# Will this change to a Trainium2 kernel pass its check?

The kernel runs 4 model parts in a row (deberta, fastc, griffin, zamba) on the 8 cores of one Trainium2 chip. It is written with Tile and Bass and kept as a source tree under src/, which a build step joins into one file. The check builds it, runs it in the instruction-level simulator with the race detector on, and compares the outputs with a reference. The source before the change passes.

## The change

~~~diff
--- a/src/common/stream.py
+++ b/src/common/stream.py
@@ -7,8 +7,8 @@
     (17, 3, ()), (20, 3, ()), (23, 2, ()), (25, 2, ()), (0, 2, (0,)), (2, 2, (1,)),
     (4, 3, (1, 2)), (7, 3, (2, 3)), (10, 1, (3,)), (11, 2, (4,)), (13, 2, (4, 5)), (15, 2, (5,)),
     (17, 2, (6,)), (19, 2, (6, 7)), (21, 2, (7,)), (23, 3, (8, 9)), (0, 3, (10, 11)), (3, 3, (11, 12)),
-    (6, 2, (12, 13)), (8, 2, (13,)), (10, 2, (14, 15)), (12, 3, (15, 16)), (15, 3, (17, 18)), (18, 2, (18, 19)),
-    (20, 2, (19, 20)),
+    (6, 2, (12, 13)), (8, 2, (13,)), (10, 2, (14, 15)), (12, 4, (15, 16, 17)), (16, 4, (17, 18, 19)), (20, 2, (19, 20)),
+    (22, 2, (20, 21)),
 )
 def ring(nc, tc, arena):
     put = lambda n, first, units: arena.put(f"load{n}", [P, units * UNIT], BF16, WEIGHTS[0] + first * UNIT * 2)
--- a/src/zamba/enter.py
+++ b/src/zamba/enter.py
@@ -1,7 +1,7 @@
 from concourse import mybir
 from src.common import clock, stream
 from src.zamba.config import BLOCKS, EPS, GET, HEADS, IN, K, PUT, T, TAPS
-from src.zamba.plan import W_U, W_Z
+from src.zamba.plan import U_COLS, W_U, W_Z
 ACT, ALU, AXIS = mybir.ActivationFunctionType, mybir.AluOpType, mybir.AxisListType
 ORDER = (PUT, GET, 0, 1, 2, 3)
 def squares(g, yt):
@@ -70,7 +70,7 @@
         if n == 0:
             w = z.w_dt[:, k, :]
         elif n <= BLOCKS:
-            at = k % 4 * 768 + ORDER[n - 1] * 128
+            at = k % 4 * U_COLS + ORDER[n - 1] * 128
             w = slots[k // 4][:, at : at + 128]
         else:
             at = k % 4 * 512 + (n - 1 - BLOCKS) * 128
--- a/src/zamba/load.py
+++ b/src/zamba/load.py
@@ -5,7 +5,7 @@
 from src.common.arena import P
 from src.common.stream import rows
 from src.zamba.config import BLOCKS, GET, HEADS, K, PUT, TAPS, V
-from src.zamba.plan import G_A, G_O, NCOLS, TAP, W_U, W_Z
+from src.zamba.plan import G_A, G_O, NCOLS, TAP, U_COLS, W_U, W_Z
 ACT, ALU = mybir.ActivationFunctionType, mybir.AluOpType
 def run(g):
     z, pid = g.zamba, g.c.pid
@@ -56,10 +56,10 @@
         dve.tensor_tensor(z.w_dt[:], z.raw_dt[:, 0:K, :], z.raw_dt[:, K:, :], ALU.add).then_inc(joined, 1)
 def join(g, n):
     nc, z, w = g.nc, g.zamba, stream.slot(g, n)
-    width, half = (512, n - W_Z) if n < W_U else (768, n - W_U)
+    width, half = (512, n - W_Z) if n < W_U else (U_COLS, n - W_U)
     scaled_b = g.sem.act[0]
     scaled_a, joined = g.sem.dve[:2]
-    done = {(scaled_a, 4): [], (scaled_b, 4): [], (joined, 4): [w[:], z.cols[:]]}
+    done = {(scaled_a, 4): [], (scaled_b, 4): [], (joined, 4 if n < W_U else 6): [w[:], z.cols[:]]}
     with g.tc.tile_critical(name=f"za_join{n}", done=done):
         for k in range(4):
             part = lambda i: w[:, (i * 4 + k) * width : (i * 4 + k + 1) * width]
@@ -69,4 +69,10 @@
             nc.vector.wait_ge(scaled_a, k + 1)
             nc.vector.wait_ge(scaled_b, k + 1)
             nc.vector.tensor_tensor(part(0), part(0), part(1), ALU.add).then_inc(joined, 1)
+        if n >= W_U:
+            cols = w[:, 0 : 4 * U_COLS].rearrange("p (k n) -> p k n", k=4)
+            for e in range(2):
+                nc.vector.wait_ge(joined, 4 + e)
+                src = cols[:, :, bass.ds(g.c.pid // 4 * P + (512 + 256 * e), P)]
+                nc.vector.tensor_copy(cols[:, :, 512 + P * e : 640 + P * e], src).then_inc(joined, 1)
 
--- a/src/zamba/plan.py
+++ b/src/zamba/plan.py
@@ -3,6 +3,7 @@
 from src.common.stream import rows
 from src.zamba.config import BLOCKS, COLS, HEADS, K, T, TAPS, V
 G_A, G_O, TAP = 0, 16, 20
+U_COLS = 1024
 NCOLS = TAP + TAPS * BLOCKS
 W_Z, W_U, W_O = 25, 27, 29
 NEXT = 31
@@ -60,9 +61,8 @@
         out[W_U + h] = []
         for i in range(2):
             part = rows(w("u"), i * K + 4 * h, i * K + 4 * h + 4)
-            first = i * 4 * 768
-            out[W_U + h] += [(first, part[:, :, bass.ds(pid * 512, 512)], 0, 768)]
-            out[W_U + h] += [(first + 512 + P * e, part[:, :, bass.ds(pid // 4 * P + (V + 256 * e), P)], 0, 768) for e in range(2)]
+            first = i * 4 * U_COLS
+            out[W_U + h] += [(first, part[:, :, bass.ds(pid * 512, 512)], 0, U_COLS), (first + 512, part[:, :, V:], 0, U_COLS)]
         out[W_O + h] = [(0, rows(w("o"), 2 * h, 2 * h + 2))]
     return out
 
~~~

## Review

The change moves stream units, widens the U slots to 1024 columns and adds vector copies. What does src/common/stream.py set for the ring: slots, units and waits?

~~~text
$ cat -n src/common/stream.py | sed -n '1,80p'
1	from types import SimpleNamespace
2	from src.common.arena import BF16, P, WEIGHTS, recut
3	UNIT = 2048
4	TURNS = 8
5	PLACES = (
6	    (0, 2, ()), (2, 3, ()), (5, 3, ()), (8, 3, ()), (11, 3, ()), (14, 3, ()),
7	    (17, 3, ()), (20, 3, ()), (23, 2, ()), (25, 2, ()), (0, 2, (0,)), (2, 2, (1,)),
8	    (4, 3, (1, 2)), (7, 3, (2, 3)), (10, 1, (3,)), (11, 2, (4,)), (13, 2, (4, 5)), (15, 2, (5,)),
9	    (17, 2, (6,)), (19, 2, (6, 7)), (21, 2, (7,)), (23, 3, (8, 9)), (0, 3, (10, 11)), (3, 3, (11, 12)),
10	    (6, 2, (12, 13)), (8, 2, (13,)), (10, 2, (14, 15)), (12, 3, (15, 16)), (15, 3, (17, 18)), (18, 2, (18, 19)),
11	    (20, 2, (19, 20)),
12	)
13	def ring(nc, tc, arena):
14	    put = lambda n, first, units: arena.put(f"load{n}", [P, units * UNIT], BF16, WEIGHTS[0] + first * UNIT * 2)
15	    return SimpleNamespace(
16	        slots=[put(n, first, units) for n, (first, units, _) in enumerate(PLACES)],
17	        landed=[tc.alloc_semaphore(f"landed{i}") for i in range(TURNS)],
18	        freed=[tc.alloc_semaphore(f"freed{i}") for i in range(TURNS)],
19	        calm=tc.alloc_semaphore("calm"),
20	    )
21	def slot(g, n):
22	    return g.ring.slots[n]
23	def feed(g, first, last, calm=0):
24	    for n in range(first, last + 1):
25	        load(g, n, g.loads[n], calm)
26	def free(g, n, reader):
27	    reader.then_inc(g.ring.freed[n % TURNS], 1)
28	def arrived(g, first):
29	    first.then_inc(g.ring.calm, 1)
30	def load(g, n, pieces, calm):
31	    sp, tensor = g.nc.sync, slot(g, n)
32	    landed = g.ring.landed[n % TURNS]
33	    with g.tc.tile_critical(name=f"load{n}", done={(landed, 16 * len(pieces)): [tensor[:]]}):
34	        if calm:
35	            sp.wait_ge(g.ring.calm, calm)
36	        for m in PLACES[n][2]:
37	            sp.wait_ge(g.ring.freed[m % TURNS], m // TURNS + 1)
38	        for first, view, *rest in pieces:
39	            lane, step = (*rest, 0)[:2] if rest else (0, view.shape[-1])
40	            lanes, runs = view.shape[0], [[step, view.shape[1]]] if len(view.shape) == 3 else []
41	            if runs and not step:
42	                lanes, runs = lanes * view.shape[1], []
43	            out = tensor[lane : lane + lanes, first : first + 1]
44	            sp.dma_start(out=recut(out, [out.ap[0], *runs, [1, view.shape[-1]]]), in_=view).then_inc(landed, 16)
45	def rows(w, lo, hi):
46	    return w[lo * P : hi * P, :].rearrange("(k p) n -> p k n", p=P)
47	def cols(w, at, n):
48	    return w[:, at : at + n].rearrange("(k p) n -> p k n", p=P)
49	def rows_inner(w):
50	    return w[:, :].rearrange("(p k) n -> p k n", p=P)
51	def bring(g, name, sem, queue, items):
52	    done = {(sem, 16 * len(items)): list({out.tensor.name: g.arena.whole(out) for out, _ in items}.values())}
53	    with g.tc.tile_critical(name=name, done=done):
54	        for out, view in items:
55	            queue.dma_start(out=out, in_=view).then_inc(sem, 16)
~~~

The ring frees by freed[n % 8] and places by hand; new loads 27 to 30 cover units 12-15, 16-19, 20-21 and 22-23 and wait for 15-17, 17-19, 19-20 and 20-21. How does src/zamba/load.py scale and join halves, and what does g.c.pid serve there?

~~~text
$ cat -n src/zamba/load.py | sed -n '1,80p'
1	import concourse.bass as bass
2	import numpy as np
3	from concourse import mybir
4	from src.common import stream, vectors
5	from src.common.arena import P
6	from src.common.stream import rows
7	from src.zamba.config import BLOCKS, GET, HEADS, K, PUT, TAPS, V
8	from src.zamba.plan import G_A, G_O, NCOLS, TAP, W_U, W_Z
9	ACT, ALU = mybir.ActivationFunctionType, mybir.AluOpType
10	def run(g):
11	    z, pid = g.zamba, g.c.pid
12	    w = lambda n: g.ins["zamba_" + n]
13	    items = [(z.rows[at : at + k, :], w(n)[:].rearrange("(k p) -> k p", p=P)) for at, n, k in ((G_A, "g_a", 2 * K), (G_O, "g_o", HEADS))]
14	    val = w("taps")[:, bass.ds(pid * 512, 512)].rearrange("j (b p) -> b j p", p=P)
15	    items += [(z.rows[TAP + 4 * b : TAP + 4 * b + TAPS, :], val[b]) for b in range(HEADS)]
16	    for e, b in enumerate((PUT, GET)):
17	        items += [(z.rows[TAP + 4 * b : TAP + 4 * b + TAPS, :], w("taps")[:, bass.ds(pid // 4 * P + (V + 256 * e), P)])]
18	    items += [(z.skip[:], w("skip")[:].unsqueeze(0).partition_broadcast(P))]
19	    items += [(z.head[:, i : i + 1], w(n)[:].unsqueeze(1)) for i, n in enumerate(("dt_bias", "a_log"))]
20	    items += [(z.tri[:], g.nc.inline_tensor(np.triu(np.ones((P, P), np.float32)), name="tri_c")[:, :])]
21	    items += [(z.raw_dt[:], rows(w("w_dt"), 0, 2 * K))]
22	    stream.bring(g, "za_small", g.sem.small[3], g.nc.sync, items)
23	def prepare(g):
24	    nc, z = g.nc, g.zamba
25	    dve, act = nc.vector, nc.scalar
26	    turned, raised = g.sem.pe[0], g.sem.act[0]
27	    listed, tapped, rated, joined = g.sem.dve[:4]
28	    cleared = g.sem.pool[0]
29	    done = {
30	        (turned, 1): [z.rows[:], g.c.eye[:]],
31	        (listed, 1): [z.cols[:], *g.arena.held(6)],
32	        (raised, 1): [],
33	        (tapped, BLOCKS * TAPS): [z.taps[:]],
34	        (rated, 3): [z.rate[:], z.head[:], z.sel[:], g.c.eye32[:]],
35	        (joined, 3): [z.raw_dt[:], z.w_dt[:], z.cols[:]],
36	        (cleared, 2): [z.ones[:], z.one[:]],
37	    }
38	    with g.tc.tile_critical(name="za_prepare", done=done):
39	        for t in (z.ones, z.one):
40	            nc.gpsimd.memset(t[:], 1.0).then_inc(cleared, 1)
41	        vectors.turn(g, z.rows, z.cols, NCOLS, 6, (turned, 1), listed)
42	        act.activation(z.rate[:, 1:2], z.head[:, 1:2], ACT.Exp).then_inc(raised, 1)
43	        dve.tensor_copy(z.rate[:, 0:1], z.head[:, 0:1]).then_inc(rated, 1)
44	        dve.tensor_copy(z.sel[:], g.c.eye32[0:HEADS, 0:HEADS].unsqueeze(2).to_broadcast([HEADS, HEADS, P])).then_inc(rated, 1)
45	        dve.wait_ge(raised, 1)
46	        dve.tensor_scalar(z.rate[:, 1:2], z.rate[:, 1:2], -1.0, None, ALU.mult).then_inc(rated, 1)
47	        dve.wait_ge(listed, 1)
48	        for b in range(BLOCKS):
49	            for j in range(TAPS):
50	                at = TAP + 4 * b + j
51	                dve.tensor_scalar(z.taps[:, b, j, :], g.c.eye[:], z.cols[:, at : at + 1], None, ALU.mult).then_inc(tapped, 1)
52	        for i in range(2):
53	            gain = z.cols[:, G_A + i * K : G_A + (i + 1) * K].unsqueeze(2).to_broadcast([P, K, HEADS])
54	            dve.tensor_tensor(z.raw_dt[:, i * K : (i + 1) * K, :], z.raw_dt[:, i * K : (i + 1) * K, :], gain, ALU.mult).then_inc(joined, 1)
55	        dve.wait_ge(joined, 2)
56	        dve.tensor_tensor(z.w_dt[:], z.raw_dt[:, 0:K, :], z.raw_dt[:, K:, :], ALU.add).then_inc(joined, 1)
57	def join(g, n):
58	    nc, z, w = g.nc, g.zamba, stream.slot(g, n)
59	    width, half = (512, n - W_Z) if n < W_U else (768, n - W_U)
60	    scaled_b = g.sem.act[0]
61	    scaled_a, joined = g.sem.dve[:2]
62	    done = {(scaled_a, 4): [], (scaled_b, 4): [], (joined, 4): [w[:], z.cols[:]]}
63	    with g.tc.tile_critical(name=f"za_join{n}", done=done):
64	        for k in range(4):
65	            part = lambda i: w[:, (i * 4 + k) * width : (i * 4 + k + 1) * width]
66	            gain = lambda i: z.cols[:, G_A + i * K + 4 * half + k : G_A + i * K + 4 * half + k + 1]
67	            nc.scalar.activation(part(1), part(1), ACT.Copy, scale=gain(1)).then_inc(scaled_b, 1)
68	            nc.vector.tensor_scalar(part(0), part(0), gain(0), None, ALU.mult).then_inc(scaled_a, 1)
69	            nc.vector.wait_ge(scaled_a, k + 1)
70	            nc.vector.wait_ge(scaled_b, k + 1)
71	            nc.vector.tensor_tensor(part(0), part(0), part(1), ALU.add).then_inc(joined, 1)
~~~

join scales part 1 on nc.scalar and part 0 on nc.vector, adds on nc.vector, and pid stands there in bass.ds of DRAM views in sync transfers; the new copies index SBUF by g.c.pid on nc.vector. Where in src/ is pid made, and where is it used to index a tile?

~~~text
$ grep -rnE '\bpid\b|partition_id|program_id' src
src/griffin/rows.py:9:    g.nc.sync.dma_start(out=g.griffin.x[:], in_=y1[bass.ds(g.c.pid * OWN, OWN), :])
src/deberta/project.py:33:        nc.vector.tensor_copy(d.qb[:], d.qt[:, bass.ds(g.c.pid % 2 * 384, 384)]).then_inc(queried, 1)
src/deberta/project.py:36:    odd = g.c.pid % 2
src/deberta/attend.py:98:    out = d.mixt[lanes, 4 + 384 * m : 388 + 384 * m] if m < 2 else d.mixt[lanes, bass.ds(g.c.pid % 2 * 384 + 4, 384)]
src/deberta/load.py:9:    odd, own = g.c.pid % 2, g.c.pid * OWN
src/schedule.py:13:    g.loads = de_plan.loads(g.ins) | fc_plan.loads(g.ins) | gr_plan.loads(g.ins) | za_plan.loads(g.ins, g.c.pid)
src/common/consts.py:43:        self.pid = nc.partition_id()
src/common/consts.py:44:        nc.sync.dma_start(out=self.table[:], in_=core[bass.ds(self.pid, 1), :].partition_broadcast(P))
src/fastc/load.py:8:    f, own = g.fastc, g.c.pid * OWN
src/zamba/close.py:9:    g.nc.sync.dma_start(out=g.zamba.x[:], in_=y2[:, :, bass.ds(g.c.pid % 4 * COLS, COLS)])
src/zamba/plan.py:55:def loads(ins, pid):
src/zamba/plan.py:64:            out[W_U + h] += [(first, part[:, :, bass.ds(pid * 512, 512)], 0, 768)]
src/zamba/plan.py:65:            out[W_U + h] += [(first + 512 + P * e, part[:, :, bass.ds(pid // 4 * P + (V + 256 * e), P)], 0, 768) for e in range(2)]
src/zamba/load.py:11:    z, pid = g.zamba, g.c.pid
src/zamba/load.py:14:    val = w("taps")[:, bass.ds(pid * 512, 512)].rearrange("j (b p) -> b j p", p=P)
src/zamba/load.py:17:        items += [(z.rows[TAP + 4 * b : TAP + 4 * b + TAPS, :], w("taps")[:, bass.ds(pid // 4 * P + (V + 256 * e), P)])]
~~~

project.py line 33 uses pid on nc.vector. load.py gave the join of W_U halves through stream.slot and nothing of its readers. Which lines of src/ call free, feed, arrived, landed, freed or calm, and with which numbers?

~~~text
$ grep -rnE 'stream\.(free|feed|arrived|load|slot)|\.landed|\.freed|\.calm|calm=' src
src/griffin/recur.py:13:    w = stream.slot(g, W_GATE)
src/griffin/recur.py:37:    pe, r, w = g.nc.tensor, g.griffin, stream.slot(g, W_GATE)
src/griffin/recur.py:44:                stream.free(g, W_IN, last)
src/griffin/mlp.py:12:    w_mlp, w_down = stream.slot(g, W_MLP), stream.slot(g, W_DOWN)
src/griffin/mlp.py:37:    pe, r, w = g.nc.tensor, g.griffin, stream.slot(g, W_MLP)
src/griffin/mlp.py:46:                stream.arrived(g, last)
src/griffin/mlp.py:49:    nc, r, w = g.nc, g.griffin, stream.slot(g, W_DOWN)
src/griffin/mlp.py:60:            stream.free(g, W_MLP, last)
src/griffin/mlp.py:79:            stream.free(g, W_DOWN, first)
src/griffin/rows.py:17:    w = [stream.slot(g, W_O + h) for h in range(2)]
src/griffin/rows.py:57:                    stream.free(g, W_O + k, last)
src/griffin/rows.py:69:            stream.free(g, W_GATE, first)
src/griffin/enter.py:39:    w = stream.slot(g, W_IN)
src/griffin/enter.py:72:                stream.arrived(g, last)
src/griffin/load.py:32:    w_in, w_gate = stream.slot(g, W_IN), stream.slot(g, W_GATE)
src/deberta/mix.py:40:                stream.arrived(g, last)
src/deberta/mix.py:43:    stream.free(g, W_O, last)
src/deberta/attend.py:59:                    stream.free(g, W_QKV, last)
src/deberta/load.py:13:    stream.feed(g, W_QKV, W_QKV)
src/deberta/load.py:20:    stream.feed(g, W_O, W_UP + 2)
src/deberta/load.py:31:    d.w_qkv, d.w_o = stream.slot(g, W_QKV), stream.slot(g, W_O)
src/deberta/load.py:32:    d.w_up, d.w_down = ([stream.slot(g, n + i) for i in range(3)] for n in (W_UP, W_DOWN))
src/schedule.py:45:    stream.feed(g, 5, 11, 1)
src/schedule.py:48:    stream.feed(g, 12, 14)
src/schedule.py:63:    stream.feed(g, 15, 23, 2)
src/schedule.py:67:    stream.feed(g, 24, 25)
src/schedule.py:69:    stream.feed(g, 26, 27)
src/schedule.py:87:    stream.feed(g, 28, 28, 3)
src/schedule.py:111:            stream.feed(g, 29, 30, 4)
src/common/stream.py:19:        calm=tc.alloc_semaphore("calm"),
src/common/stream.py:23:def feed(g, first, last, calm=0):
src/common/stream.py:27:    reader.then_inc(g.ring.freed[n % TURNS], 1)
src/common/stream.py:29:    first.then_inc(g.ring.calm, 1)
src/common/stream.py:32:    landed = g.ring.landed[n % TURNS]
src/common/stream.py:35:            sp.wait_ge(g.ring.calm, calm)
src/common/stream.py:37:            sp.wait_ge(g.ring.freed[m % TURNS], m // TURNS + 1)
src/common/ffn.py:14:                    stream.free(g, loads[q * 4 + i], last)
src/common/ffn.py:28:            stream.free(g, loads[f], last)
src/fastc/project.py:15:    w = stream.slot(g, W_QKV)
src/fastc/project.py:37:    w = stream.slot(g, W_QKV)
(55 lines in all)
~~~

The feeds of loads 5 to 30 stand at lines 45 to 111 of schedule.py, two earlier ones in deberta/load.py (13 and 20): 28 with calm 3, 29 and 30 with calm 4. What stands in schedule.py from line 80 on, around joins and those feeds?

~~~text
$ cat -n src/schedule.py | sed -n '79,135p'
79	    gr_load.prepare(g)
80	    tables.fetch(g, ACT.Gelu_apprx_tanh)
81	    lanes = (slice(0, 96), slice(96, 128))
82	    with Exchange(g.tc, [r.us[at, :, :] for at in lanes]) as x:
83	        gr_enter.run(g)
84	        for i, u in enumerate((r.uc[0:MAIN, :], r.tail_uc[TAIL_AT, :])):
85	            view = r.us[lanes[i], :, :].rearrange_multi_partition("(r q) k t -> r q k t", r=8)
86	            x.gather(i, u.rearrange_multi_partition("(q k) t -> q k t", k=CHUNKS), "R q k t -> S R q k t", view)
87	    stream.feed(g, 28, 28, 3)
88	    tables.fetch(g, ACT.Exp)
89	    za_load.prepare(g)
90	    za_load.join(g, 25)
91	    za_load.join(g, 26)
92	    gr_rows.residual(g)
93	    with Exchange(g.tc, [r.mixr[at, :, :] for at in lanes]) as x:
94	        gr_recur.run(g)
95	        for i, mix in enumerate((r.mix[0:MAIN, :], r.tail_mix[TAIL_AT, :])):
96	            view = r.mixr[lanes[i], :, :].rearrange_multi_partition("(r q) k a -> r q k a", r=8)
97	            x.scatter(i, mix.rearrange_multi_partition("(q k) (s a) -> q k s a", k=CHUNKS, s=8), "R q k S a -> S R q k a", view)
98	    za_load.join(g, 27)
99	    with Exchange(g.tc, [r.hs2[:], r.xts[:]]) as x:
100	        gr_rows.run(g)
101	        x.gather(0, r.ht[:].rearrange("p k t -> p (k t)"), "R p f -> S p R f")
102	        x.scatter(1, r.xt[:], "R p S a -> S p R a")
103	    sp.dma_start(out=g.outs[1][:, :], in_=g.y_all[1][:, :, :].rearrange("r p f -> (r p) f"))
104	    tables.fetch(g, ACT.Gelu_apprx_tanh)
105	    za_load.join(g, 28)
106	    for h, (part, parts) in enumerate(((r.part0, r.parts0), (r.part1, r.parts1))):
107	        with Exchange(g.tc, [parts[:]]) as x:
108	            gr_mlp.run(g, h)
109	            x.scatter(0, part[:], "R p S t -> S p R t")
110	        if h == 0:
111	            stream.feed(g, 29, 30, 4)
112	    tables.fetch(g, ACT.Softplus)
113	def zamba(g):
114	    r, z, sp = g.griffin, g.zamba, g.nc.sync
115	    g.nc.gpsimd.memset(z.raw[:, :, 0:3], 0.0)
116	    with Exchange(g.tc, [z.h[:], z.all_sums[:]]) as x:
117	        gr_mlp.add_up(g, 0)
118	        x.gather(0, r.yt0[:], "R p t -> S p R t")
119	        za_enter.squares(g, r.yt0)
120	        x.gather(1, z.sums[:], "R p q -> S p R q")
121	    gr_mlp.add_up(g, 1)
122	    y2 = g.y_all[2][:, :, :].rearrange("(h q p) r d -> h p q r d", h=2, p=128)
123	    with Exchange(g.tc, [y2[0], y2[1]]) as x:
124	        za_enter.run(g)
125	        for h, y in enumerate((r.y0, r.y1)):
126	            x.gather(h, y[:], "R p q d -> S p q R d")
127	    tables.fetch(g, ACT.Exp)
128	    za_mix.run(g)
129	    za_close.residual(g)
130	    sp.dma_start(out=g.outs[2][:, :], in_=g.y_all[2][:, :, :].rearrange("t r d -> t (r d)"))
131	    flat = lambda t: t[:]
132	    with Exchange(g.tc, [z.all_sums2[:], z.outs0[:], z.outs1[:]]) as x:
133	        za_close.squares(g)
134	        x.gather(0, z.sums2[:], "R p q -> S p R q")
135	        for q, out in enumerate((z.out0, z.out1)):
~~~

Load 30 now waits for the free of load 21, which no line of PLACES waited for before. Which numbers does src/griffin/plan.py give W_IN, W_GATE, W_O, W_MLP and W_DOWN?

~~~text
$ cat -n src/griffin/plan.py | sed -n '1,75p'
1	from src.common.arena import BF16, F32, P
2	from src.common.stream import rows
3	from src.griffin.config import CHUNKS, D, IN, KD, KF, KI, OWN, SIDE_BY_SIDE, T, TAIL, TAPS
4	B_Y, B_U, B_R, B_I, RATE, TAP = 0, 1, 2, 3, 4, 5
5	TAIL_COLS, RATE0 = 9, 18
6	G_M = 19
7	NCOLS = 27
8	W_IN, W_GATE, W_O, W_MLP, W_DOWN = 19, 20, 21, 23, 24
9	CONSTS = {
10	    "rows": (0, [P, P], BF16),
11	    "cols": (256, [P, NCOLS], F32),
12	    "half": (384, [P, 2], F32),
13	    "decay": (416, [P, 3], F32),
14	    "gain": (448, [P, 2, KI], BF16),
15	    "flat": (480, [P, 2 * SIDE_BY_SIDE + D], BF16),
16	    "taps": (2944, [P, TAPS, P], BF16),
17	    "tail_taps": (3968, [SIDE_BY_SIDE, TAPS, TAIL], BF16),
18	    "w_in_tail": (4288, [P, KI, SIDE_BY_SIDE], BF16),
19	    "w_gate_tail": (5120, [P, CHUNKS, SIDE_BY_SIDE], BF16),
20	}
21	END = 7200
22	WORK = {
23	    "hs": (0, [104, IN], BF16),
24	    "own": (1024, [P, KI, 96], BF16),
25	    "ss": (1792, [104, 4], F32),
26	    "x": (1856, [OWN, IN], BF16),
27	    "mixr": (2880, [P, CHUNKS, OWN], BF16),
28	    "sq2": (4160, [OWN, 2, IN], F32),
29	    "xh": (8256, [OWN, 2, D], BF16),
30	    "ht": (12352, [P, KD, OWN], BF16),
31	    "xt": (13376, [P, KD, OWN], BF16),
32	    "h": (14848, [P, 8, KI * 96], BF16),
33	    "act": (14848, [P, 2, 256], BF16),
34	    "hid0": (15872, [P, KF, 256], BF16),
35	    "hid1": (17408, [P, KF, 256], BF16),
36	    "us": (20992, [P, CHUNKS, T], BF16),
37	    "hs2": (20992, [P, 8, KD * OWN], BF16),
38	    "side": (31232, [P, T], BF16),
39	    "tail_side": (32256, [SIDE_BY_SIDE, T], BF16),
40	    "u": (33280, [P, 3 + T], BF16),
41	    "tail_u": (34336, [SIDE_BY_SIDE, 3 + T], BF16),
42	    "uc": (35392, [P, T], BF16),
43	    "tail_uc": (36416, [SIDE_BY_SIDE, T], BF16),
44	    "mix": (37440, [P, T], BF16),
45	    "tail_mix": (38464, [SIDE_BY_SIDE, T], BF16),
46	    "th": (39488, [SIDE_BY_SIDE, 2, 256], F32),
47	    "xts": (41632, [P, 8, OWN], BF16),
48	    "keep": (43296, [P, 2, T], F32),
49	    "gate": (47392, [P, 2, T], F32),
50	    "feed": (51488, [P, 2, T], F32),
51	    "part0": (43296, [P, KD, 256], BF16),
52	    "part1": (47392, [P, KD, 256], BF16),
53	    "parts0": (51488, [P, 8, 256], BF16),
54	    "parts1": (55584, [P, 8, 256], BF16),
55	    "yt0": (59680, [P, 256], BF16),
56	    "yt1": (60192, [P, 256], BF16),
57	    "y0": (42656, [P, 2, P], BF16),
58	    "y1": (13504, [P, 2, P], BF16),
59	}
60	def loads(ins):
61	    w = lambda n: ins["griffin_w_" + n]
62	    out = {W_IN: [], W_GATE: []}
63	    for i, n in enumerate("yu"):
64	        halves = w(n)[:, :].rearrange("(h p k) n -> h p (k n)", h=2, p=P)
65	        out[W_IN] += [((2 * i + h) * KI * 160, halves[h]) for h in range(2)]
66	    for i, n in enumerate("ri"):
67	        out[W_GATE] += by_chunks(w(n), 160, 0, CHUNKS, i * CHUNKS * 160)
68	    for h in range(2):
69	        out[W_O + h] = by_chunks(w("o"), D, 5 * h, 5, 0)
70	    out[W_MLP] = [(i * 8 * 384, rows(w("m" + n), 0, 8)) for i, n in enumerate(("gate", "up"))]
71	    out[W_DOWN] = [(0, rows(w("mdown"), 0, KF))]
72	    return out
73	def by_chunks(matrix, n, first, count, at):
74	    m = matrix[:, :].rearrange("(c q k) n -> c q (k n)", c=8, k=CHUNKS)[:, :, first * n : (first + count) * n]
75	    return [(at, m[:, 0:12, :], 0), (at, m[:, 12:16, :], 96)]
~~~

The listing of stream calls was cut at 40 of 55 lines. Which lines of src/fastc were hidden?

~~~text
$ grep -rnE 'stream\.|W_[A-Z]+ *[=,]|\.U\(' src/fastc
src/fastc/project.py:15:    w = stream.slot(g, W_QKV)
src/fastc/project.py:37:    w = stream.slot(g, W_QKV)
src/fastc/project.py:53:    pe, f, w = g.nc.tensor, g.fastc, stream.slot(g, W_QKV)
src/fastc/project.py:63:        stream.free(g, W_QKV, last)
src/fastc/plan.py:9:F1_UP, F1_DOWN, W_QKV, W_MID, W_PW2, F2_UP, F2_DOWN = 8, 10, 12, 13, 14, 15, 17
src/fastc/conv.py:7:from src.fastc.plan import COLS, FLAT, W_MID, W_PW2
src/fastc/conv.py:15:    w_mid, w_pw2 = stream.slot(g, W_MID), stream.slot(g, W_PW2)
src/fastc/conv.py:40:                    stream.free(g, W_MID, last)
src/fastc/conv.py:50:        stream.free(g, W_PW2, last)
src/fastc/conv.py:53:    pe, f, w = g.nc.tensor, g.fastc, stream.slot(g, W_MID)
src/fastc/attend.py:10:    w = stream.slot(g, W_MID)
src/fastc/attend.py:53:            stream.arrived(g, last)
src/fastc/attend.py:72:    nc, f, w = g.nc, g.fastc, stream.slot(g, W_MID)
src/fastc/load.py:16:    stream.bring(g, "fc_small", g.sem.small[8], g.nc.sync, items)
src/fastc/half.py:33:    w_up, w_down = ([stream.slot(g, at + i) for i in range(2)] for at in (first_up, first_down))
src/fastc/half.py:43:        w_pw2 = stream.slot(g, W_PW2)[:, 0 : KC * D]
src/fastc/half.py:44:        done[(doubled, 1)] = [stream.slot(g, W_PW2)[:]]
~~~

Griffin loads are W_IN 19, W_GATE 20, W_O 21 and 22, W_MLP 23, W_DOWN 24; load 28 now waits for the free of 19, called at recur.py line 44. What stands ahead of that free in src/griffin/recur.py?

~~~text
$ cat -n src/griffin/recur.py | sed -n '1,80p'
1	from concourse import mybir
2	from src.common import clock, stream
3	from src.griffin.config import CHUNKS, HALF, MAIN, SIDE_BY_SIDE, TAIL, TAIL_AT
4	from src.griffin.plan import W_GATE, W_IN
5	ACT, ALU = mybir.ActivationFunctionType, mybir.AluOpType
6	BLOCK = slice(0, MAIN)
7	LANES = (BLOCK, TAIL_AT)
8	def run(g):
9	    r, arena = g.griffin, g.arena
10	    made = g.sem.pe[0]
11	    bent, raised, rooted = g.sem.act[:3]
12	    capped, squared, opened, fed, run_, mixed = g.sem.dve[:6]
13	    w = stream.slot(g, W_GATE)
14	    done = {
15	        (made, 6): [r.us[:], w[:], r.w_gate_tail[:], r.flat[:], g.c.ones[:], g.c.eye[:], *arena.held(7)],
16	        (bent, 6): [r.half[:], *arena.held(0, 2, 4, 5)],
17	        (raised, 4): [r.th[:], r.decay[:]],
18	        (rooted, 4): [],
19	        (capped, 4): [],
20	        (squared, 4): [],
21	        (opened, 4): [r.uc[:], r.tail_uc[:]],
22	        (fed, 4): [],
23	        (run_, 4): [r.keep[:], r.feed[:]],
24	        (mixed, 4): [r.gate[:], r.side[:], r.tail_side[:], r.mix[:], r.tail_mix[:]],
25	    }
26	    with g.tc.tile_critical(name="gr_recur", done=done):
27	        clock.keep(g, 7, 28)
28	        for h in range(2):
29	            gates(g, h, made)
30	            bend(g, h, made, bent, raised)
31	            shrink(g, h, bent, raised, capped, squared, opened)
32	        for h in range(2):
33	            trail(g, h, squared, opened, rooted, fed, run_, mixed)
34	def cols(h):
35	    return slice(h * HALF, h * HALF + HALF)
36	def gates(g, h, made):
37	    pe, r, w = g.nc.tensor, g.griffin, stream.slot(g, W_GATE)
38	    for i in range(3):
39	        out = g.arena.bank(3 * h + i)[0 : MAIN if i < 2 else SIDE_BY_SIDE, 0:HALF]
40	        for k in range(CHUNKS):
41	            weights = w[:, (i * CHUNKS + k) * 160 : (i * CHUNKS + k) * 160 + MAIN] if i < 2 else r.w_gate_tail[:, k, :]
42	            last = pe.matmul(out, lhsT=weights, rhs=r.us[:, k, cols(h)], start=k == 0, stop=i < 2 and k == CHUNKS - 1)
43	            if h == i == k == 0:
44	                stream.free(g, W_IN, last)
45	        if i == 2:
46	            last = pe.matmul(out, lhsT=r.flat[:, SIDE_BY_SIDE : 2 * SIDE_BY_SIDE], rhs=g.c.ones[:, 0:HALF], start=False, stop=True)
47	        last.then_inc(made, 1)
48	def bend(g, h, made, bent, raised):
49	    act, r = g.nc.scalar, g.griffin
50	    bank = lambda i: g.arena.bank(3 * h + i)[:, 0:HALF]
51	    for i, (out, src, bias) in enumerate(((r.keep[BLOCK, 0, cols(h)], bank(0)[BLOCK], r.half[BLOCK, 0:1]), (r.gate[BLOCK, 0, cols(h)], bank(1)[BLOCK], r.half[BLOCK, 1:2]))):
52	        act.wait_ge(made, 3 * h + i + 1)
53	        act.activation(out, src, ACT.Tanh, scale=0.5, bias=bias).then_inc(bent, 1)
54	    act.wait_ge(made, 3 * h + 3)
55	    act.activation(r.th[:, h, :], bank(2)[0:SIDE_BY_SIDE], ACT.Tanh, scale=0.5).then_inc(bent, 1)
56	    act.wait_ge(bent, 3 * h + 1)
57	    act.activation(r.keep[BLOCK, 0, cols(h)], r.keep[BLOCK, 0, cols(h)], ACT.Exp, scale=r.decay[BLOCK, 0:1], bias=r.decay[BLOCK, 0:1]).then_inc(raised, 1)
58	    act.wait_ge(bent, 3 * h + 3)
59	    act.activation(r.keep[TAIL_AT, 1, cols(h)], r.th[0:TAIL, h, :], ACT.Exp, scale=r.decay[0:TAIL, 2:3], bias=r.decay[0:TAIL, 2:3]).then_inc(raised, 1)
60	def shrink(g, h, bent, raised, capped, squared, opened):
61	    dve, r = g.nc.vector, g.griffin
62	    inputs = ((r.gate[BLOCK, 0, cols(h)], r.uc[BLOCK, cols(h)]), (r.th[TAIL_AT, h, :], r.tail_uc[TAIL_AT, cols(h)]))
63	    for i, lanes in enumerate(LANES):
64	        keep = r.keep[lanes, i, cols(h)]
65	        dve.wait_ge(raised, 2 * h + i + 1)
66	        dve.tensor_scalar(keep, keep, 1.0, None, ALU.min).then_inc(capped, 1)
67	        gate, u = inputs[i]
68	        dve.wait_ge(bent, 3 * h + 2 + i)
69	        dve.scalar_tensor_tensor(r.gate[lanes, i, cols(h)], gate, 1.0, u, ALU.add, ALU.mult).then_inc(opened, 1)
70	        dve.wait_ge(capped, 2 * h + i + 1)
71	        dve.tensor_tensor(r.feed[lanes, i, cols(h)], keep, keep, ALU.mult).then_inc(squared, 1)
72	def trail(g, h, squared, opened, rooted, fed, run_, mixed):
73	    act, dve, r = g.nc.scalar, g.nc.vector, g.griffin
74	    for i, lanes in enumerate(LANES):
75	        feed = r.feed[lanes, i, cols(h)]
76	        act.wait_ge(squared, 2 * h + i + 1)
77	        act.activation(feed, feed, ACT.Sqrt, scale=-1.0, bias=1.0).then_inc(rooted, 1)
78	    for i, lanes in enumerate(LANES):
79	        n = 2 * h + i
80	        keep, gate, feed = (t[lanes, i, cols(h)] for t in (r.keep, r.gate, r.feed))
~~~

Frees of 20, 21 and 22 stand at rows.py lines 57 and 69, and a sync transfer at line 9. In what order do the sync transfers, frees and readers stand in src/griffin/rows.py?

~~~text
$ cat -n src/griffin/rows.py | sed -n '1,80p'
1	from concourse import bass, mybir
2	from src.common import clock, stream
3	from src.common.arena import BF16
4	from src.griffin.config import CHUNKS, D, EPS, IN, KD, OWN, SIDE_BY_SIDE
5	from src.griffin.plan import G_M, W_GATE, W_O
6	ACT, ALU = mybir.ActivationFunctionType, mybir.AluOpType
7	def residual(g):
8	    y1 = g.y_all[1][:, :, :].rearrange("r p f -> (r p) f")
9	    g.nc.sync.dma_start(out=g.griffin.x[:], in_=y1[bass.ds(g.c.pid * OWN, OWN), :])
10	def run(g):
11	    nc, r, arena = g.nc, g.griffin, g.arena
12	    summed, turned = g.sem.pe[:2]
13	    squared, halved, copied, filed = g.sem.act[:4]
14	    added, scaled, kept, gained = g.sem.dve[:4]
15	    rooted = g.sem.pool[0]
16	    outs = [arena.bank(6 + h)[0:OWN, :] for h in range(2)]
17	    w = [stream.slot(g, W_O + h) for h in range(2)]
18	    banks = [arena.bank(i, BF16)[:, 0 : KD * OWN].rearrange("p (k t) -> p k t", k=KD) for i in (0, 2)]
19	    done = {
20	        (summed, 2): [r.mixr[:], r.x[:], r.flat[:], g.c.pick[:], *(t[:] for t in w)],
21	        (squared, 2): [r.sq2[:]],
22	        (added, 2): [],
23	        (rooted, 1): [g.c.root[:]],
24	        (scaled, 1): [],
25	        (halved, 1): [r.ss[:]],
26	        (kept, 1): arena.held(6),
27	        (copied, 1): arena.held(7),
28	        (turned, 2): [r.xh[:], g.c.eye[:], g.c.ones[:], *arena.held(4)],
29	        (gained, 1): [r.ht[:], r.cols[:], *arena.held(0)],
30	        (filed, 1): [r.xt[:], *arena.held(2)],
31	    }
32	    with g.tc.tile_critical(name="gr_rows", done=done):
33	        add_up(g, outs, w, summed)
34	        for h in range(2):
35	            nc.scalar.wait_ge(summed, h + 1)
36	            nc.scalar.activation(r.sq2[:, h, :], outs[h], ACT.Square, accum_out=r.ss[0:OWN, h : h + 1]).then_inc(squared, 1)
37	        root = r.ss[0:OWN, 3:4]
38	        nc.vector.wait_ge(squared, 2)
39	        nc.vector.tensor_tensor(r.ss[0:OWN, 2:3], r.ss[0:OWN, 0:1], r.ss[0:OWN, 1:2], ALU.add).then_inc(added, 1)
40	        nc.vector.wait_ge(added, 1)
41	        nc.vector.tensor_scalar(r.ss[0:OWN, 2:3], r.ss[0:OWN, 2:3], 1.0 / D, EPS, ALU.mult, ALU.add).then_inc(added, 1)
42	        nc.gpsimd.wait_ge(added, 2)
43	        nc.gpsimd.tensor_tensor(root, r.ss[0:OWN, 2:3], g.c.root[0:OWN, :], ALU.pow).then_inc(rooted, 1)
44	        nc.vector.wait_ge(rooted, 1)
45	        nc.vector.tensor_scalar(r.xh[:, 0, 0:IN], outs[0], root, None, ALU.mult).then_inc(scaled, 1)
46	        nc.scalar.wait_ge(rooted, 1)
47	        nc.scalar.activation(r.xh[:, 0, IN:D], outs[1], ACT.Copy, scale=root).then_inc(halved, 1)
48	        nc.vector.tensor_copy(r.xh[:, 1, 0:IN], outs[0]).then_inc(kept, 1)
49	        nc.scalar.copy(r.xh[:, 1, IN:D], outs[1]).then_inc(copied, 1)
50	        clock.keep(g, 4, 8)
51	        for i, (left, right) in enumerate(((scaled, halved), (kept, copied))):
52	            for k in range(KD):
53	                if k in (0, KD // 2):
54	                    nc.tensor.wait_ge(right if k else left, 1)
55	                last = nc.tensor.transpose(banks[i][:, k, :], r.xh[:, i, k * 128 : (k + 1) * 128], g.c.eye[0:OWN, 0:OWN])
56	                if i == 0 and k < 2:
57	                    stream.free(g, W_O + k, last)
58	            last.then_inc(turned, 1)
59	        nc.vector.wait_ge(turned, 1)
60	        gain = r.cols[:, G_M : G_M + KD].unsqueeze(2).to_broadcast([128, KD, OWN])
61	        nc.vector.tensor_tensor(r.ht[:], banks[0], gain, ALU.mult).then_inc(gained, 1)
62	        nc.scalar.wait_ge(turned, 2)
63	        nc.scalar.copy(r.xt[:], banks[1]).then_inc(filed, 1)
64	def add_up(g, outs, w, summed):
65	    pe, r = g.nc.tensor, g.griffin
66	    for h, out in enumerate(outs):
67	        first = pe.matmul(out, lhsT=g.c.eye[0:OWN, 0:OWN], rhs=r.x[:], start=True, stop=False)
68	        if h == 0:
69	            stream.free(g, W_GATE, first)
70	        pe.matmul(out, lhsT=g.c.pick[:, 0, 0:OWN], rhs=r.flat[:, 2 * SIDE_BY_SIDE + h * 512 : 2 * SIDE_BY_SIDE + (h + 1) * 512], start=False, stop=False)
71	    clock.keep(g, 4, 40)
72	    for h, out in enumerate(outs):
73	        for k in range(CHUNKS):
74	            at = k % 5 * D + h * 512
75	            last = pe.matmul(out, lhsT=r.mixr[:, k, :], rhs=w[k // 5][:, at : at + 512], start=False, stop=k == CHUNKS - 1)
76	        last.then_inc(summed, 1)
~~~

Load 28 now stands in the sync queue waiting for freed of 19, raised by the first matmul of gates in recur.py (lines 42-44), and the Exchange of r.mixr opens between. Hazards: a block there, joined counts, 28 and 30 overwriting 19 and 21. Is the w_u second dimension V + 512, so that the slice from V fills exactly columns 512 to 1023?

~~~text
$ grep -rnE 'w_u\b|zamba_w|^[A-Z, ]*\bV\b.* = |^(K|T|HEADS|COLS|BLOCKS|IN).* = |ffn\.(rise|fall)|4608|\.shape ==|"zamba' src
src/griffin/config.py:1:T, D, W, F = 512, 1024, 1280, 3072
src/griffin/config.py:3:IN = D // 2
src/griffin/config.py:4:KI, KD, KF = IN // 128, D // 128, F // 8 // 128
src/griffin/config.py:7:TAIL_AT = slice(64, 104)
src/griffin/config.py:9:TAPS = 4
src/griffin/plan.py:5:TAIL_COLS, RATE0 = 9, 18
src/deberta/config.py:1:T, D, HEADS, E, F = 768, 768, 12, 64, 3072
src/deberta/config.py:2:KC, FC = D // 128, F // 128
src/deberta/plan.py:6:COLS = 39
src/deberta/ffn.py:28:        ffn.rise(g, d.x1t, None, up, d.cols[:, B_UP : B_UP + FC], ACT.Gelu_apprx_tanh, d.hid, (4, 5, 6, 7), {8: W_UP, 16: W_UP + 1}, grouped, lit)
src/deberta/ffn.py:31:        ffn.fall(g, d.hid, outs, down, False, {0: W_UP + 2, 8: W_DOWN, 16: W_DOWN + 1, 23: W_DOWN + 2}, lit, True)
src/deberta/attend.py:7:TILES, GROUPS = 9, 3
src/common/stream.py:4:TURNS = 8
src/common/consts.py:6:TABLE = 104
src/fastc/config.py:1:T, D, HEADS, E, F = 768, 512, 8, 64, 2048
src/fastc/config.py:2:KC, FC = D // 128, F // 128
src/fastc/config.py:5:TAPS = 9
src/fastc/project.py:8:Q, K, V = range(3)
src/fastc/plan.py:4:COLS = {n: KC * i for i, n in enumerate(("g_f1", "b_f1", "g_a", "b_a", "g_c", "b_c", "g_dw", "b_dw", "g_f2", "b_f2"))}
src/fastc/plan.py:5:TAP = 10 * KC
src/fastc/half.py:54:        ffn.rise(g, f.ht, fed(g), up, bias, ACT.Silu, f.hid, (0, 1, 2, 3), {8: first_up}, grouped, lit)
src/fastc/half.py:56:        ffn.fall(g, f.hid, [total], down, n == 2, {0: first_up + 1, 8: first_down, 15: first_down + 1}, lit, False)
src/zamba/config.py:1:T, D, V, HEADS, N = 256, 2048, 4096, 4, 128
src/zamba/config.py:2:IN = D // 2
src/zamba/config.py:3:K = IN // 128
src/zamba/config.py:4:BLOCKS = HEADS + 2
src/zamba/config.py:6:TAPS = 4
src/zamba/config.py:8:COLS = D // 8
src/zamba/config.py:10:    return {"zamba_w_z": (None, every), "zamba_w_dt": (None, every), "zamba_w_o": (every, None), "zamba_g_o": (every,),
src/zamba/config.py:11:            "zamba_dt_bias": (every,), "zamba_a_log": (every,), "zamba_skip": (every,)}
src/zamba/plan.py:56:    w = lambda n: ins["zamba_w_" + n]
src/zamba/load.py:12:    w = lambda n: g.ins["zamba_" + n]
~~~

The grep shows V 4096 in zamba/config.py line 1 but not the shape of w_u. Load 30 counts freed[5] to 3, with terms 5, 13 and 21: does conv.py free 13 once only?

~~~text
$ cat -n src/fastc/conv.py | sed -n '10,66p'
10	    nc, f, arena, s = g.nc, g.fastc, g.arena, g.sem.norm
11	    widened, swept, summed = g.sem.pe[:3]
12	    opened = g.sem.act[0]
13	    gated = g.sem.dve[0]
14	    total, swept_rows = arena.bank(STREAM)[0:ROWS, :], arena.bank(2)[0:ROWS, :]
15	    w_mid, w_pw2 = stream.slot(g, W_MID), stream.slot(g, W_PW2)
16	    done = norm_done(g, f.ht) | {
17	        (widened, 2): [f.ht[:], w_mid[:]],
18	        (opened, KC): [],
19	        (gated, KC + 1): [f.gate[:], f.cols[:], g.c.table[:], *arena.held(0)],
20	        (swept, 1): [f.u[:], f.taps[:]],
21	        (s.tallied, 6): [f.bn[:]],
22	        (s.rooted, 2): [g.c.root[:]],
23	        (s.centred_d, 4): [f.mv[:], *arena.held(2)],
24	        (s.flipped, 4): [f.cen[:], g.c.eye[:], g.c.ones[:], *arena.held(6)],
25	        (s.fed_a, 2 + KC): [f.u2[:], f.ht[:], *arena.held(4, 5)],
26	        (summed, 1): [f.u2[:], f.flat[:], g.c.pick[:], w_pw2[:], *arena.held(STREAM)],
27	    }
28	    done = {key: held for key, held in done.items() if key not in ((s.tallied, 3), (s.rooted, 1), (s.centred_d, 2), (s.flipped, 2), (s.fed_a, 2))}
29	    with g.tc.tile_critical(name="fc_conv", done=done):
30	        norm(g, 0, total, None, EPS2, "g_c", "b_c", f.ht)
31	        widen(g, widened)
32	        gate(g, widened, opened, gated)
33	        clock.keep(g, 6, 4)
34	        nc.tensor.wait_ge(gated, KC + 1)
35	        for k in range(KC):
36	            for j in range(TAPS):
37	                out = swept_rows[:, k * 128 : (k + 1) * 128]
38	                last = nc.tensor.matmul(out, lhsT=f.u[:, k, j : j + ROWS], rhs=f.taps[:, j, k, :], start=j == 0, stop=j == TAPS - 1)
39	                if j == k == 0:
40	                    stream.free(g, W_MID, last)
41	        last.then_inc(swept, 1)
42	        norms.moments(g, 1, [(swept_rows, (swept, 1))], f.bn, f.mv, EPS)
43	        norms.centre(g, 1, [("dve", swept_rows[:, half], f.cen[:, half]) for half in HALVES], f.mv)
44	        clock.keep(g, 6, 7)
45	        parts = (((0, 1), 4, (s.centred_d, 3), "act"), ((2, 3), 5, (s.centred_d, 4), "act"))
46	        norms.flip(g, 1, f.cen[:], parts, f.u2, f.cols[:, COLS["g_dw"] : COLS["g_dw"] + KC], f.cols[:, COLS["b_dw"] : COLS["b_dw"] + KC], ACT.Silu)
47	        for k in range(KC):
48	            nc.tensor.wait_ge(s.fed_a, 2 + k + 1)
49	            last = nc.tensor.matmul(total, lhsT=f.u2[:, k, :], rhs=w_pw2[:, k * D : (k + 1) * D], start=False, stop=False, skip_group_check=True)
50	        stream.free(g, W_PW2, last)
51	        nc.tensor.matmul(total, lhsT=g.c.pick[:, FLAT["b_pw2"], 0:ROWS], rhs=f.flat[:], start=False, stop=True, skip_group_check=True).then_inc(summed, 1)
52	def widen(g, widened):
53	    pe, f, w = g.nc.tensor, g.fastc, stream.slot(g, W_MID)
54	    for half in (1, 0):
55	        bank = g.arena.bank(half)[:, 0 : KC * ROWS].rearrange("p (b t) -> p b t", b=KC)
56	        for b in range(KC):
57	            at = (half * KC + b) * 128
58	            for k in range(KC):
59	                if half and b == 0:
60	                    pe.wait_ge(*fed(g)[k])
61	                last = pe.matmul(bank[:, b, :], lhsT=w[:, k * 2 * D + at : k * 2 * D + at + 128], rhs=f.ht[:, k, :], start=k == 0, stop=k == KC - 1)
62	        last.then_inc(widened, 1)
63	def gate(g, widened, opened, gated):
64	    act, dve, f = g.nc.scalar, g.nc.vector, g.fastc
65	    bank = lambda half: g.arena.bank(half)[:, 0 : KC * ROWS].rearrange("p (b t) -> p b t", b=KC)
66	    bias = lambda half, b: f.cols[:, COLS["b_pw1"] + half * KC + b : COLS["b_pw1"] + half * KC + b + 1]
~~~

conv.py line 40 frees 13 once, under j == k == 0. The new copies slice SBUF by a register on nc.vector inside a section, as project.py line 33 seems to. Is that line within a tile_critical with done=, on an SBUF source, with the same form of bass.ds on pid?

~~~text
$ cat -n src/deberta/project.py | sed -n '8,48p'
8	def run(g):
9	    nc, d, arena = g.nc, g.deberta, g.arena
10	    turned, projected = g.sem.pe[:2]
11	    laid_a, keyed = g.sem.act[:2]
12	    laid_d, queried, listed = g.sem.dve[:3]
13	    packed = g.sem.pool[0]
14	    done = {
15	        (turned, 7): [d.x0[:], d.x1[:], d.x2[:], d.rows[:], g.c.eye[:]],
16	        (laid_a, 3): [d.xt[:], *arena.held(4)],
17	        (laid_d, 3): [d.xt[:], *arena.held(5)],
18	        (packed, 6): [d.w[:], d.w_qkv[:]],
19	        (projected, 4): [d.xt[:], d.w[:]],
20	        (listed, 1): [d.cols[:], *arena.held(6)],
21	        (queried, 3): [d.qt[:], d.qb[:], d.cols[:], *arena.held(0, 2)],
22	        (keyed, 4): [d.ka[:], d.kb[:], d.cols[:], *arena.held(1, 3)],
23	    }
24	    with g.tc.tile_critical(name="de_project", done=done):
25	        pack(g, packed)
26	        for i in range(6):
27	            turn_x(g, i, turned, laid_a, laid_d)
28	        vectors.turn(g, d.rows, d.cols, COLS, 6, (turned, 7), listed)
29	        for j in range(2):
30	            project(g, j, packed, laid_a, laid_d, projected)
31	            finish(g, j, listed, projected, queried, keyed)
32	        nc.vector.wait_ge(queried, 2)
33	        nc.vector.tensor_copy(d.qb[:], d.qt[:, bass.ds(g.c.pid % 2 * 384, 384)]).then_inc(queried, 1)
34	def pack(g, packed):
35	    pool, d = g.nc.gpsimd, g.deberta
36	    odd = g.c.pid % 2
37	    for n in range(3):
38	        w = d.w_qkv[:, n * 1152 : (n + 1) * 1152].rearrange("p (k m) -> p k m", k=KC)
39	        pool.tensor_copy(d.w[:, n, :, 0:E], w[:, :, bass.ds(odd * P, E)]).then_inc(packed, 1)
40	        pool.tensor_copy(d.w[:, n, :, E:P], w[:, :, E:P]).then_inc(packed, 1)
41	def turn_x(g, i, turned, laid_a, laid_d):
42	    nc, d = g.nc, g.deberta
43	    bank = g.arena.bank(4 + i % 2, BF16)[:, 0:D].rearrange("p (k t) -> p k t", k=KC)
44	    laid, engine, copy = (laid_d, nc.vector, nc.vector.tensor_copy) if i % 2 else (laid_a, nc.scalar, nc.scalar.copy)
45	    if i >= 2:
46	        nc.tensor.wait_ge(laid, i // 2)
47	    for k in range(KC):
48	        last = nc.tensor.transpose(bank[:, k, :], (d.x0, d.x1, d.x2)[i // 2][:, i % 2, :].rearrange("p (f k) -> p k f", k=KC)[:, k, :], g.c.eye[:])
~~~

project.py lines 33 and 39 already slice SBUF by pid inside a section with done=. config.py gives V 4096, but the shape of w_u was not shown, so its width stays open. Does the changed kernel pass the build, the race detector and the comparison?

## Verdict

1. The change widens U slots 27 and 28 to four units, moves 29 and 30 to units 20-21 and 22-23, loads the whole tail from V, and picks columns by pid in join.
2. Overlaps: 27 (12-15) meets 15, 16, 17; 28 (16-19) meets 17, 18, 19; 29 meets 19, 20; 30 meets 20, 21. PLACES waits for each.
3. Weightiest risk, a block: load 28 stands in the sync queue before recur.py line 44 frees 19. That first gates matmul needs r.us and W_GATE (load 20). Between them schedule.py shows one explicit sync transfer, r.x (rows.py 9), read only later by add_up. A deadlock is unlikely; the scheduler's final order was not seen.
4. Counts: load 30 waits freed[5] >= 3, from 5, 13, 21 (deberta/ffn.py 31, conv.py 40, rows.py 57), PE increments. Line 57 follows add_up's reads of 21.
5. Join: with pid // 4 = 1, copy 0 reads 640-767 and copy 1 overwrites it after joined >= 5, so they are ordered; done is 4 + 2 = 6. The highest source end is 128 + 768 + 128 = 1024, in bounds. Precedent for register slices: project.py 33, 39.
6. Open: w_u's width was not printed; V + 512 is likely, as old pieces reach V + 256 + 128 + 128.

Forecast: passes.

## The check

~~~text
tile_stack_deberta_fastc_griffin_zamba.py: 41 modules, 2230 lines
Relative error of output 0 in the simulator: 3.128e-03
Relative error of output 1 in the simulator: 4.646e-03
Relative error of output 2 in the simulator: 7.461e-03
Relative error of output 3 in the simulator: 8.662e-03
1 passed
~~~

## What the pass rests on

The check passed, so the in-order joined waits, places and forward wait of load 28 held in this run. The wait on joined before each column copy is the candidate. Do lines of the docs say whether two instructions of one engine race when no semaphore stands between them?

~~~text
$ grep -rnE 'same engine|same-engine|within one engine|one engine'"'"'s (instructions|own)|in-order.*(race|hazard)' docs
(library or docs, not printed)
~~~

Which lines of src/zamba/load.py now hold the wait on joined and the copies, and does each line occur once?

~~~text
$ grep -rnE 'joined|range\(2\)|tensor_copy' src/zamba/load.py
27:    listed, tapped, rated, joined = g.sem.dve[:4]
35:        (joined, 3): [z.raw_dt[:], z.w_dt[:], z.cols[:]],
43:        dve.tensor_copy(z.rate[:, 0:1], z.head[:, 0:1]).then_inc(rated, 1)
44:        dve.tensor_copy(z.sel[:], g.c.eye32[0:HEADS, 0:HEADS].unsqueeze(2).to_broadcast([HEADS, HEADS, P])).then_inc(rated, 1)
52:        for i in range(2):
54:            dve.tensor_tensor(z.raw_dt[:, i * K : (i + 1) * K, :], z.raw_dt[:, i * K : (i + 1) * K, :], gain, ALU.mult).then_inc(joined, 1)
55:        dve.wait_ge(joined, 2)
56:        dve.tensor_tensor(z.w_dt[:], z.raw_dt[:, 0:K, :], z.raw_dt[:, K:, :], ALU.add).then_inc(joined, 1)
61:    scaled_a, joined = g.sem.dve[:2]
62:    done = {(scaled_a, 4): [], (scaled_b, 4): [], (joined, 4 if n < W_U else 6): [w[:], z.cols[:]]}
71:            nc.vector.tensor_tensor(part(0), part(0), part(1), ALU.add).then_inc(joined, 1)
74:            for e in range(2):
75:                nc.vector.wait_ge(joined, 4 + e)
77:                nc.vector.tensor_copy(cols[:, :, 512 + P * e : 640 + P * e], src).then_inc(joined, 1)
~~~

The grep of docs pointed to 02-vector-engine.md line 325, which reports, as measured on trn2 in the default relaxed ordering mode, in two cases, stale reads by a vector instruction that directly follows the one writing its input when no semaphore stands between the two; load.py shows the wait ahead of the column copies once, at line 75. Does the race detector report the copies when that wait is taken away?

The wait on joined at line 75 of src/zamba/load.py holds each column copy on nc.vector until all four adds have written their part of slot 27 or 28, and holds the second copy until the first is complete. Between two instructions of this section's body no wait comes from Tile, so without the line nothing orders the copy's read behind the add of k = 3, which writes the same columns. The race detector should report that read and write of the load27 slot on the vector engine, in the section za_join27, as a data race.

~~~diff
--- a/src/zamba/load.py
+++ b/src/zamba/load.py
@@ -72,7 +72,6 @@
         if n >= W_U:
             cols = w[:, 0 : 4 * U_COLS].rearrange("p (k n) -> p k n", k=4)
             for e in range(2):
-                nc.vector.wait_ge(joined, 4 + e)
                 src = cols[:, :, bass.ds(g.c.pid // 4 * P + (512 + 256 * e), P)]
                 nc.vector.tensor_copy(cols[:, :, 512 + P * e : 640 + P * e], src).then_inc(joined, 1)
 
~~~

The build should succeed and the simulated run should stop with a data race, RaceCondition, on the tensor load27 between a vector copy and the vector add of za_join27; no deadlock and no wrong values should be reported.

~~~text
tile_stack_deberta_fastc_griffin_zamba.py: 41 modules, 2229 lines
E   concourse.bass_interp.WorkerRaceCondition: Worker process crashed during simulation: 1 (exit code 1), 2 (exit code 1), 3 (exit code 1), 4 (exit code 1), 5 (exit code 1), 6 (exit code 1), 7 (exit code 1), 8 (exit code 1)
E   Worker 1 raised bass_rust.RaceCondition: Single-core race (core 0)
E   READ(timed_kernel/load27_121) without proper synchronization with prior op WRITE(timed_kernel/load27_121) which is DVE instruction #290, but this READ is only synchronized with DVE instructions through #289.
E   Prior Instruction I-2961 : DVE TensorTensor wait:S[act0]>=68 out=[dt.bfloat16@timed_kernel/load27_121_set+3072:[[8192, 128], [1, 1024]]] in=[dt.bfloat16@timed_kernel/load27_121_set+3072:[[8192, 128], [1, 1024]], dt.bfloat16@timed_kernel/load27_121_set+7168:[[8192, 128], [1, 1024]]] op=AluOpType.add  update:S[dve1]++1 layer=timed_kernel
E   Current Instruction I-2962 : DVE TensorCopy out=[dt.bfloat16@timed_kernel/load27_121_set+512:[[8192, 128], [1024, 4], [1, 128]]] in=[dt.bfloat16@timed_kernel/load27_121_set:R[DVE_tmp_5744][[8192, 128], [1024, 4], [1, 128]]]  update:S[dve1]++1 layer=timed_kernel
E   Prior WRITE AP: PhysicalAccessPattern(ap=[[8192, 128], [1, 1024]], offset=3072, dtype=dt.bfloat16, dynamic_ap_info=None, memref='timed_kernel/load27_121', memsetref='timed_kernel/load27_121_set', shape_register=None, bass_ap=None)
E   Current READ AP: PhysicalAccessPattern(ap=[[8192, 128], [1024, 4], [1, 128]], offset=512, dtype=dt.bfloat16, dynamic_ap_info=None, memref='timed_kernel/load27_121', memsetref='timed_kernel/load27_121_set', shape_register=None, bass_ap=None)
E   Shadow view of prior WRITE:1791
E   Shadow view of current READ:1792
E   Prior Instruction Traceback:
E     File "test_sim_stack_deberta_fastc_griffin_zamba.py", line 1161, in test_tile_stack_deberta_fastc_griffin_zamba
E       _rtest()
E     File "test_sim_stack_deberta_fastc_griffin_zamba.py", line 867, in test_tile_stack_deberta_fastc_griffin_zamba
E       _ret = tile_stack_deberta_fastc_griffin_zamba_kernel(tc, ins, outs)
E     File "src/main.py:28, in tile_stack_deberta_fastc_griffin_zamba_kernel
E       schedule__run(g)
E     File "src/schedule.py:35, in schedule__run
E       schedule__griffin(g)
E     File "src/schedule.py:98, in schedule__griffin
E       zamba_load__join(g, 27)
E     File "src/zamba/load.py:71, in zamba_load__join
E       nc.vector.tensor_tensor(part(0), part(0), part(1), zamba_load__ALU.add).then_inc(joined, 1)
E   Current Instruction Traceback:
E     File "test_sim_stack_deberta_fastc_griffin_zamba.py", line 1161, in test_tile_stack_deberta_fastc_griffin_zamba
E       _rtest()
E     File "test_sim_stack_deberta_fastc_griffin_zamba.py", line 867, in test_tile_stack_deberta_fastc_griffin_zamba
E       _ret = tile_stack_deberta_fastc_griffin_zamba_kernel(tc, ins, outs)
E     File "src/main.py:28, in tile_stack_deberta_fastc_griffin_zamba_kernel
E       schedule__run(g)
E     File "src/schedule.py:35, in schedule__run
E       schedule__griffin(g)
E     File "src/schedule.py:98, in schedule__griffin
E       zamba_load__join(g, 27)
E     File "src/zamba/load.py:76, in zamba_load__join
E       nc.vector.tensor_copy(cols[:, :, 512 + common_arena__P * e : 640 + common_arena__P * e], src).then_inc(joined, 1)
E   caused by RuntimeError: in instruction I-2962: OpDebugInfo(OpDebugInfoData { op_name: None, tensorizer_id: None, filename: Some("tile_stack_deberta_fastc_griffin_zamba.py"), lineno: Some(1957), bass_funcname: Some("zamba_load__join"), kernel_name: Some("test_tile_stack_deberta_fastc_griffin_zamba:timed_kernel"), 
E   (The other workers' errors are in this exception's `raised`, and on stderr.)
1 failed
~~~

## Why

In src/zamba/load.py, join adds the halves of slots 27 and 28 on nc.vector, then copies the pid-chosen columns within the same slot. The wait on joined at line 75 puts the first copy behind all four adds and the second behind the first. With that line removed, the run stopped with RaceCondition: the first copy's read of load27 was not synchronized with the preceding add's write. The removal took both waits away, so it does not isolate the one between the copies; nor do the runs isolate the new places in stream.py or load 28's wait for the free of 19. In join, before the change and in the version that passed, each vector instruction reading what an earlier vector instruction of its section wrote stood behind a semaphore wait for that write; without line 75, the run failed.

Read before the verdict: src/common/stream.py:1-80, src/zamba/load.py:1-80, src/schedule.py:79-135, src/griffin/plan.py:1-75, src/griffin/recur.py:1-80, src/griffin/rows.py:1-80, src/fastc/conv.py:10-66, src/deberta/project.py:8-48.
